# Will this change to a Trainium2 kernel pass its check?

The kernel runs 3 model parts in a row (gpt2xl, stablelm, starcoder3) on the 8 cores of one Trainium2 chip. It is written with Tile and Bass and kept as a source tree under src/, which a build step joins into one file. The check builds it, runs it in the instruction-level simulator with the race detector on, and compares the outputs with a reference. The source before the change passes.

## The change

~~~diff
--- a/src/gpt2xl/attention.py
+++ b/src/gpt2xl/attention.py
@@ -23,8 +23,8 @@
             probs[n] = scores.probabilities(m, s, slot, half, m.PT[n % 2], m.bank[3:6], row, (read.get(n - 2),))
 def run_a(m, state):
     with section(m, "attend_a") as s:
-        steps(m, s, -1, 5, state)
+        steps(m, s, -1, c.SLOTS + 1, state)
 def run_b(m, state):
     with section(m, "attend_b") as s:
-        steps(m, s, 5, len(UNITS) + 1, state)
+        steps(m, s, c.SLOTS + 1, len(UNITS) + 1, state)
 
--- a/src/gpt2xl/config.py
+++ b/src/gpt2xl/config.py
@@ -1,4 +1,4 @@
-T, D, HD, SLOTS = 768, 1600, 64, 4
+T, D, HD, SLOTS = 768, 1600, 64, 3
 BLOCKS, HALF = 6, 384
 KT = 13
 OWN = 16
--- a/src/gpt2xl/exchanges.py
+++ b/src/gpt2xl/exchanges.py
@@ -3,9 +3,7 @@
     for blocks in ((0, 2), (2, 3)) if not half else ((0, 3),):
         lo = 16 * c.place(3 * half + blocks[0])
         hi = lo + 16 * (blocks[1] - blocks[0])
-        src = m.mix[half][:, blocks[0]:blocks[1], :]
-        x.scatter(m.mixown[lo:hi, :, :], src[:, :, 0:192], "R (S a) i f -> S (i a) R f")
-        x.scatter(m.mix24[lo:hi, :, :], src[:, :, 192:256], "R (S a) i f -> S (i a) R f")
+        x.scatter(m.mixown[lo:hi, :, :], m.mix[half][:, blocks[0]:blocks[1], :], "R (S a) i f -> S (i a) R f")
 def gather_h2(m, x):
     for h in range(2):
         x.gather(m.h2T[h].rearrange("p r k t -> p r (k t)"), m.h2own[:, h].rearrange("p k t -> p (k t)"), "R p f -> S p R f")
--- a/src/gpt2xl/front.py
+++ b/src/gpt2xl/front.py
@@ -1,9 +1,9 @@
 from src.common import consts, warm
 from src.common.lines import section
 from src.gpt2xl import config as c
-from src.gpt2xl import loads, norm1, pads, qkv, vectors
-ORDER = ("S0 S1 C0 S2 T0 C1 S3 T1 V0 C2 S4 T2 v0 V1 C3 S5 T3 v1 V2 C4 Q00 v2 T4 C5 Q01 T5 K00 K01 "
-         "V3 v3 V4 v4 Q10 V5 v5 Q11 K10 K11").split()
+from src.gpt2xl import head24, loads, norm1, pads, qkv, vectors
+ORDER = ("S0 S1 C0 S2 T0 C1 S3 T1 V0 C2 S4 T2 v0 V1 C3 S5 T3 v1 V2 C4 A0 v2 T4 C5 S6 A1 T5 C6 A2 T6 "
+         "V3 v3 L V4 v4 B0 l V5 v5 B1 B2").split()
 def start(m):
     m.pid = m.nc.sync.partition_id()
     with section(m, "start") as s:
@@ -12,29 +12,35 @@
 def run(m):
     with section(m, "front") as s:
         x = [None] * 3
-        w = {"V": loads.heads(m, s, m.wv, "w_v")}
+        w = {"V": loads.v(m, s)}
         x.append(loads.x(m, s, 3))
         bv = vectors.of_values(m, s)
         x.append(loads.x(m, s, 4))
-        w["Q"] = loads.heads(m, s, m.wq, "w_q")
+        w["0"] = loads.qk(m, s, 0)
         x.append(loads.x(m, s, 5))
         stage = vectors.of_heads(m, s)
-        w["K"] = loads.heads(m, s, m.wk, "w_k")
+        w["1"], w["2"] = loads.qk(m, s, 1), loads.qk(m, s, 2)
+        w24, owned, b24 = loads.head24(m, s)
+        x.append(owned)
+        tables = head24.load_tables(m, s)
         vectors.rest(m, s)
         loads.mlp(m, s)
         g_a = None
         scaled, centred, turned, xhat_free, leave, used, cols = {}, {}, {}, {}, {}, 0, None
         for step in ORDER:
-            b = int(step[1])
+            b = int(step[1:] or 0)
             if step[0] == "S":
                 scaled[b] = norm1.statistics(m, s, b, x[b], centred.get(b - 2))
                 if b == 5:
                     pads.attention(m, s)
+                    pads.head24(m, s)
             elif step[0] == "C":
                 g_a = g_a or consts.turned(m, s, m.stage1, m.cols1, 0, 26, m.bank[4])
                 centred[b] = norm1.centre(m, s, b, scaled[b], xhat_free.get(b - 3))
                 if b == 5:
                     loads.out(m, s, centred[5])
+            elif step == "T6":
+                turned[b] = head24.turn(m, s, centred[b], m.xhat[0][0:96, :], m.bank[0:2], g_a)
             elif step[0] == "T":
                 turned[b], xhat_free[b] = norm1.turn(m, s, b, centred[b], g_a)
                 if b == 0:
@@ -45,9 +51,14 @@
                 bank, used = m.bank[4 + used % 4], used + 1
                 if step[0] == "V":
                     leave[b] = qkv.values(m, s, b, bank, w["V"], *turned[b])
-                    continue
-                cols = cols or consts.turned(m, s, m.stage1b, m.cols1, 26, 4, bank, stage)
-                ready = [mark for i in range(3) for mark in turned[3 * b + i]]
-                wt, dst, bias = (m.wq, m.QT, 26) if step[0] == "Q" else (m.wk, m.KTr, 28)
-                qkv.heads(m, s, wt, dst, bias, b, int(step[2]), bank, cols, w[step[0]], *ready)
+                elif step == "L":
+                    qkv24 = head24.project(m, s, bank, b24, w24, *turned[6])
+                elif step == "l":
+                    head24.split(m, s, bank, qkv24)
+                else:
+                    cols = cols or consts.turned(m, s, m.stage1b, m.cols1, 26, 3, bank, stage)
+                    half = int(step[0] == "B")
+                    ready = [mark for i in range(3) for mark in turned[3 * half + i]]
+                    qkv.heads(m, s, b, half, bank, cols, w[step[1]], *ready)
+        head24.masks(m, s, tables)
 
--- /dev/null
+++ b/src/gpt2xl/head24.py
@@ -0,0 +1,91 @@
+import numpy as np
+from concourse import bass, mybir
+from src.common import flip, gemm
+from src.common.consts import NEVER
+from src.gpt2xl import config as c
+from src.gpt2xl.norm1 import columns
+ACT = mybir.ActivationFunctionType
+ALU = mybir.AluOpType
+AX = mybir.AxisListType
+def turn(m, s, mark, xhat, banks, cols):
+    gains, biases = columns(m, 0, 13)
+    ps = flip.transposes(m, s, xhat, [(128 * k, c.krows(k)) for k in range(c.KT)], banks, 8, mark)
+    return flip.scaled(m, s, ps, lambda k: m.hTown[0:c.krows(k), k, :], gains, biases, cols, first=m.act)
+def project(m, s, bank, bias, *ready):
+    ps = bank.f32[0:96, 0:192]
+    mark = gemm.chain(m, s, ps, bank, [(m.hTown[:, k, :], m.w24[:, k, :]) for k in range(c.KT)], *ready)
+    m.dve.wait(mark, bias)
+    mark = m.dve.tick(m.nc.vector.tensor_tensor(m.qkv24, ps, m.b24, ALU.add))
+    bank.freed = (mark,)
+    s.last(m.dve, m.qkv24, m.b24, bank.f32)
+    return mark
+def split(m, s, bank, ready):
+    ps = bank.bf16[0:64, 0:192]
+    m.pe.wait(ready, *bank.freed)
+    for i in range(2):
+        inst = m.nc.tensor.transpose(ps[:, 96 * i:96 * i + 96], m.qkv24[:, 64 * i:64 * i + 64], m.ident[0:96, 0:96])
+    mark = m.pe.tick(inst)
+    s.last(m.pe, m.qkv24, m.ident, bank.f32)
+    flip.copied(m, s, m.act, m.kT24, ps[:, 96:192], mark, bank)
+    flip.copied(m, s, m.act, m.qT24[0:64, :], ps[:, 0:96], mark, bank)
+def gather(m, x):
+    x.gather(m.K24[0:64, :, :], m.kT24, "R p t -> S p R t")
+    x.gather(m.V24[:, :, 0:64], m.qkv24[:, 128:192], "R p e -> S p R e")
+def load_tables(m, s):
+    own = np.array([128 * ((p + 2) % 6) + a for p in range(6) for a in range(16)], np.float32)
+    core = 16 * np.arange(8, dtype=np.float32)
+    data = ((core[:, None] + own[None, :]).reshape(-1), (own[None, :] - core[:, None]).reshape(-1), own, core)
+    keys, queries, rows, index = (m.nc.inline_tensor(t, name) for t, name in zip(data, ("t_keys", "t_queries", "t_rows", "t_core")))
+    marks = [m.stream.load(s, dst, [(dst, t[0:768][None, :].partition_broadcast(96))]) for dst, t in zip(m.tables, (keys, queries))]
+    marks.append(m.stream.load(s, m.bounds[0], [(m.bounds[0], rows[0:96][:, None])]))
+    marks.append(m.stream.load(s, m.bounds[1], [(m.bounds[1], index[bass.ds(m.pid, 1)][None, :].partition_broadcast(96))]))
+    return marks
+def masks(m, s, ready):
+    g = m.nc.gpsimd
+    m.pool.wait(*ready)
+    for i, (op, beyond) in enumerate(((ALU.add, ALU.is_gt), (ALU.subtract, ALU.is_lt))):
+        m.pool.settle()
+        m.pool.tick(g.tensor_tensor(m.bounds[2 + i], m.bounds[0], m.bounds[1], op))
+        m.pool.settle()
+        m.pool.tick(g.tensor_scalar(m.masks24[i], m.tables[i], m.bounds[2 + i], NEVER, beyond, ALU.mult))
+    s.last(m.pool, *m.bounds, *m.tables, *m.masks24)
+def attend(m, s, banks):
+    nc, one = m.nc, m.ident[0:96, 0:96]
+    marks = []
+    for n in range(2):
+        ps = banks[n].f32[0:96, 0:384]
+        m.pe.wait(*banks[n].freed)
+        nc.tensor.matmul(ps, m.qT24, m.K24[:, 4 * n:4 * n + 4, :], start=True, stop=False)
+        m.dve.wait(m.pe.tick(nc.tensor.matmul(ps, one, m.masks24[0][:, 384 * n:384 * n + 384], start=False, stop=True)))
+        marks.append(m.dve.tick(nc.vector.tensor_reduce(m.mx24[:, n:n + 1], ps, AX.X, ALU.max)))
+        banks[n].freed = (marks[-1],)
+    m.dve.wait(marks[-1])
+    mark = m.dve.tick(nc.vector.tensor_reduce(m.negm24, m.mx24, AX.X, ALU.max, negate=True))
+    s.last(m.dve, m.mx24, m.negm24, banks[0].f32, banks[1].f32)
+    row = banks[4].bf16[0:1, 512:608]
+    m.pe.wait(mark, *banks[4].freed)
+    m.act.wait(m.pe.tick(nc.tensor.transpose(row, m.negm24, one)))
+    row = m.act.tick(nc.scalar.copy(m.qT24[64:65, :], row))
+    exps = []
+    m.pe.wait(row)
+    for n in range(2):
+        bank = banks[2 + n]
+        m.pe.wait(*bank.freed)
+        for r in range(4):
+            nc.tensor.matmul(bank.f32[0:96, 96 * r:96 * r + 96], m.K24[:, 4 * n + r, :], m.qT24, start=not r, stop=False, skip_group_check=True)
+        mask = m.masks24[1][:, 384 * n:384 * n + 384]
+        m.act.wait(m.pe.tick(nc.tensor.matmul(bank.f32[0:96, 0:384], one, mask, start=False, stop=True, skip_group_check=True)))
+        out = m.P24[:, 4 * n:4 * n + 4, :].rearrange("p r t -> p (r t)")
+        exps.append(m.act.tick(nc.scalar.activation(out, bank.f32[0:96, 0:384], ACT.Exp, scale=0.125)))
+        bank.freed = (exps[-1],)
+    s.last(m.act, m.qT24, m.P24, *(b.f32 for b in banks[2:5]))
+    ps = banks[4].f32[0:96, 0:65]
+    m.pe.wait(*exps)
+    for r in range(8):
+        inst = nc.tensor.matmul(ps, m.P24[:, r, :], m.V24[:, r, :], start=r == 0, stop=r == 7)
+    m.dve.wait(m.pe.tick(inst))
+    m.dve.wait(m.dve.tick(nc.vector.reciprocal(m.rinv24, ps[:, 64:65])))
+    banks[4].freed = (m.dve.tick(nc.vector.tensor_scalar(m.mix24, ps[:, 0:64], m.rinv24, None, ALU.mult)),)
+    s.last(m.pe, m.qT24, m.K24, m.V24, m.P24, m.ident, m.negm24, *m.masks24, *(b.f32 for b in banks))
+    s.last(m.dve, m.rinv24, m.mix24, banks[4].f32)
+
--- a/src/gpt2xl/loads.py
+++ b/src/gpt2xl/loads.py
@@ -3,9 +3,24 @@
 from src.gpt2xl import config as c
 def x(m, s, b, by=None):
     return m.stream.load(s, m.xt[b], [(m.xt[b], m.ins["gpt2xl_x"][128 * b:128 * b + 128, :])], by=by)
-def heads(m, s, dst, name):
-    w = m.ins["gpt2xl_" + name]
-    return m.stream.load(s, dst, tiled(dst[:, :, 0:192], w[:, bass.ds(m.pid * 192, 192)]) + tiled(dst[:, :, 192:256], w[:, 1536:1600]))
+def columns(m, s, dst, parts):
+    todo = []
+    for at, name, first, n in parts:
+        cols = bass.ds(m.pid * 192 + first, n) if first < 1536 else slice(first, first + n)
+        todo += tiled(dst[:, :, at:at + n], m.ins["gpt2xl_" + name][:, cols])
+    return m.stream.load(s, dst, todo)
+def qk(m, s, i):
+    parts = ([(0, "w_q", 0, 128)], [(0, "w_k", 0, 128)], [(0, "w_q", 128, 64), (64, "w_k", 128, 64)])[i]
+    return columns(m, s, m.wqk[i], parts)
+def v(m, s):
+    return columns(m, s, m.wv, [(0, "w_v", 0, 192)])
+def head24(m, s):
+    w = columns(m, s, m.w24, [(64 * i, name, 1536, 64) for i, name in enumerate(("w_q", "w_k", "w_v"))])
+    parts = [(m.xown[16 * c.place(b):16 * c.place(b) + 16, :], m.ins["gpt2xl_x"][bass.ds(m.pid * 16 + 128 * b, 16), :]) for b in range(c.BLOCKS)]
+    x = m.stream.load(s, m.xown, parts)
+    parts = [(m.b24[:, 64 * i:64 * i + 64], m.ins["gpt2xl_" + name][1536:1600][None, :].partition_broadcast(96))
+             for i, name in enumerate(("b_q", "b_k", "b_v"))]
+    return w, x, m.stream.load(s, m.b24, parts)
 def out(m, s, *after):
     m.stream.load(s, m.wo, tiled(m.wo, m.ins["gpt2xl_w_o"]), *after)
 def mlp(m, s):
@@ -13,12 +28,8 @@
     w = m.ins["gpt2xl_w_down"]
     m.stream.load(s, m.wdn, tiled(m.wdn, w[0:768, :]))
     m.stream.load(s, m.wdn6, [(m.wdn6[32 * n:32 * n + 32, :], w[768:800, 400 * n:400 * n + 400]) for n in range(4)])
-def owned(m, s):
-    parts = []
-    for b in range(c.BLOCKS):
-        lo = 16 * c.place(b)
-        parts.append((m.xown[lo:lo + 16, :], m.ins["gpt2xl_x"][bass.ds(m.pid * 16 + 128 * b, 16), :]))
-    return m.stream.load(s, m.xown, parts), m.stream.load(s, m.rowb, [(m.rowb, m.ins["gpt2xl_b_o"][None, :].partition_broadcast(96))])
+def bias_out(m, s):
+    m.stream.load(s, m.rowb, [(m.rowb, m.ins["gpt2xl_b_o"][None, :].partition_broadcast(96))])
 def bias_down(m, s):
     m.stream.load(s, m.rowd, [(m.rowd, m.ins["gpt2xl_b_down"][None, :].partition_broadcast(96))])
 
--- a/src/gpt2xl/norm1.py
+++ b/src/gpt2xl/norm1.py
@@ -1,10 +1,14 @@
 from src.common import flip, norm
 from src.gpt2xl import config as c
+def tiles(m, b):
+    n = c.ROWS if b == 6 else 128
+    return m.xown if b == 6 else m.xt[b], m.st[b % 2][0:n, :, :], m.mv[b % 2][0:n, :], m.xhat[b % 3][0:n, :]
 def statistics(m, s, b, loaded, mv_free):
-    mv = m.mv[b % 2]
-    return norm.scales(m, s, mv, c.EPS, norm.stats(m, s, m.xt[b], c.CHUNKS, m.st[b % 2], mv, (loaded, mv_free)), bias=False)[0]
+    x, st, mv, _ = tiles(m, b)
+    return norm.scales(m, s, mv, c.EPS, norm.stats(m, s, x, c.CHUNKS, st, mv, (loaded, mv_free)), bias=False)[0]
 def centre(m, s, b, scaled, xhat_free):
-    return norm.centred(m, s, m.dve, m.xhat[b % 3], m.xt[b], m.mv[b % 2], scaled, xhat_free)
+    x, _, mv, xhat = tiles(m, b)
+    return norm.centred(m, s, m.dve, xhat, x, mv, scaled, xhat_free)
 def columns(m, gain, bias):
     return [lambda k, r, at=at: m.cols1[0:r, at + k:at + k + 1] for at in (gain, bias)]
 def turn(m, s, b, mark, cols):
--- a/src/gpt2xl/pads.py
+++ b/src/gpt2xl/pads.py
@@ -1,6 +1,6 @@
 from src.gpt2xl import config as c
 def first(m):
-    for t in (m.wq, m.wk, m.wv, *m.hT):
+    for t in (*m.wqk, m.wv, m.w24, *m.hT, m.hTown):
         m.nc.gpsimd.memset(t[64:128, 12, :], 0.0)
 def attention(m, s):
     g = m.nc.gpsimd
@@ -13,6 +13,16 @@
     m.pool.settle()
     m.pool.tick(g.memset(m.V[:, :, :, 64:65], 1.0))
     s.last(m.pool, m.V, *m.QT, *m.KTr)
+def head24(m, s):
+    g = m.nc.gpsimd
+    m.pool.settle()
+    for t in (m.K24, m.qT24):
+        m.pool.tick(g.memset(t[64:128], 0.0))
+    m.pool.settle()
+    m.pool.tick(g.memset(m.K24[64:65, :, :], 1.0))
+    m.pool.settle()
+    m.pool.tick(g.memset(m.V24[:, :, 64:65], 1.0))
+    s.last(m.pool, m.K24, m.qT24, m.V24)
 def later(m, s):
     m.pool.settle()
     for t in (m.wo, m.wup):
--- a/src/gpt2xl/plan.py
+++ b/src/gpt2xl/plan.py
@@ -5,20 +5,21 @@
     m.hT = [p(f"hT{h}", "D", h * 9984, [128, c.KT, c.HALF]) for h in range(2)]
     m.h2T = [p(f"h2T{h}", "D", h * 9984, [128, 8, c.KT, 48]) for h in range(2)]
     m.recv = [p(f"recv{b}", "D", b * 3200, [128, c.D]) for b in range(c.BLOCKS)]
-    m.wq, m.wk, m.wv = (p(f"w{n}", "E", 6656 * i, [128, c.KT, 256]) for i, n in enumerate("qkv"))
+    m.wqk = [p(f"wqk{i}", "E", 3328 * i, [128, c.KT, 128]) for i in range(3)]
+    m.wv = p("wv", "E", 9984, [128, c.KT, 192])
+    m.w24 = p("w24", "E", 14976, [128, c.KT, 192])
     m.xt = [p(f"xt{b}", "A", 3200 * b, [128, c.D]) for b in range(c.BLOCKS)]
     m.xhat = [p(f"centred{i}", "F", 3072 + 3200 * i, [128, c.D]) for i in range(3)]
     m.PT = [p(f"PT{i}", "F", 7680 + 4608 * i, [128, 6, c.HALF]) for i in range(2)]
-    m.mix = [p(f"mix{h}", "F", 16896 + 1536 * h, [128, 3, 256]) for h in range(2)]
+    m.mix = [p(f"mix{h}", "F", 16896 + 1536 * h, [128, 3, 192]) for h in range(2)]
     m.mixown = p("mixown", "F", 0, [96, 8, 192])
-    m.mix24 = p("mix24", "F", 3072, [96, 8, 64])
     m.mixT = p("mixT", "F", 4096, [128, c.KT, 96])
     m.xhat2 = p("xhat2", "F", 7680, [96, c.D])
     m.h2own = p("h2own", "F", 10880, [128, 2, c.KT, 48])
     m.part = [p(f"part{b}", "F", 3200 * b, [128, c.D]) for b in range(c.BLOCKS)]
-    m.QT = [p(f"QT{h}", "G", 3072 * h, [128, c.SLOTS, c.HALF]) for h in range(2)]
-    m.KTr = [p(f"KTr{h}", "G", 6144 + 3072 * h, [128, c.SLOTS, c.HALF]) for h in range(2)]
-    m.V = p("V", "G", 12288, [128, c.BLOCKS, c.SLOTS, 65])
+    m.QT = [p(f"QT{h}", "G", 2304 * h, [128, c.SLOTS, c.HALF]) for h in range(2)]
+    m.KTr = [p(f"KTr{h}", "G", 4608 + 2304 * h, [128, c.SLOTS, c.HALF]) for h in range(2)]
+    m.V = p("V", "G", 9216, [128, c.BLOCKS, c.SLOTS, 65])
     m.hid = [p(f"hid{h}", "G", 5376 * h, [128, 6, c.HALF]) for h in range(2)]
     m.hid6 = [p(f"hid6{h}", "G", 5376 * h + 4608, [128, c.HALF]) for h in range(2)]
     m.y0 = p("y0own", "G", 10752, [96, c.D])
@@ -28,16 +29,33 @@
     m.wdn = p("wdn", "B", 20800, [128, 6, c.D])
     m.wdn6 = p("wdn6", "B", 40000, [128, 400])
     m.wup6 = p("wup6", "F", 13408, [128, c.KT, 128])
-    m.xown = p("xown", "D", 0, [96, c.D])
-    m.rowb = p("rowb", "D", 3200, [96, c.D])
     m.rowd = p("rowd", "G", 10752, [96, c.D])
     m.stage1 = p("stage1", "H", 0, [26, 128])
-    m.stage1b = p("stage1b", "H", 256, [4, 128])
+    m.stage1b = p("stage1b", "H", 256, [3, 128])
     m.stage1c = p("stage1c", "H", 512, [33, 128])
     m.st = [p(f"st{i}", "K", at, [128, 4, 6], F32) for i, at in enumerate((2304, 2112))]
     m.mv = [p(f"mv{i}", "K", at, [128, 4], F32) for i, at in enumerate((2400, 2208))]
     m.mx = [p(f"mx{i}", "K", at, [128, 3, 2], F32) for i, at in enumerate((1760, 1824))]
     m.negm = p("negm", "K", 2432, [128, c.SLOTS, c.BLOCKS])
     m.rinv = [p(f"rinv{i}", "K", at, [128, 3], F32) for i, at in enumerate((2496, 2240))]
-    m.bv = p("bv", "K", 2528, [128, 256])
+    m.bv = p("bv", "K", 2528, [128, 192])
+    last_head(m, p)
+def last_head(m, p):
+    m.xown = p("xown", "C", 0, [96, c.D])
+    m.rowb = p("rowb", "C", 3200, [96, c.D])
+    m.hTown = p("hTown", "C", 6400, [128, c.KT, 96])
+    m.b24 = p("b24", "C", 8896, [96, 192])
+    m.qkv24 = p("qkv24", "C", 9280, [96, 192])
+    m.kT24 = p("kT24", "C", 9664, [64, 96])
+    m.tables = [p(f"table{i}", "C", 9856 + 3072 * i, [96, 768], F32) for i in range(2)]
+    m.bounds = [p(f"bound{i}", "C", 16000 + 32 * i, [96, 1], F32) for i in range(4)]
+    m.masks24 = [p(f"mask24{i}", "C", 16128 + 1536 * i, [96, 768]) for i in range(2)]
+    m.K24 = p("K24", "C", 19200, [128, 8, 96])
+    m.V24 = p("V24", "C", 20736, [96, 8, 65])
+    m.qT24 = p("qT24", "C", 21792, [128, 96])
+    m.P24 = p("P24", "C", 21984, [96, 8, 96])
+    m.negm24 = p("negm24", "C", 23520, [96, 1])
+    m.mx24 = p("mx24", "C", 23552, [96, 2], F32)
+    m.rinv24 = p("rinv24", "C", 23584, [96, 1], F32)
+    m.mix24 = p("mix24", "C", 23616, [96, 64])
 
--- a/src/gpt2xl/project.py
+++ b/src/gpt2xl/project.py
@@ -13,7 +13,7 @@
     flat = m.mixown.rearrange("p r f -> p (r f)")
     ps = flip.transposes(m, s, flat, [(128 * k, 128) for k in range(12)], banks, 8)
     last = banks[1].bf16[0:64, 4 * n:5 * n]
-    mark = m.pe.tick(nc.tensor.transpose(last, m.mix24[:, 0, :], m.ident[0:n, 0:n]))
+    mark = m.pe.tick(nc.tensor.transpose(last, m.mix24, m.ident[0:n, 0:n]))
     s.last(m.pe, m.mix24, banks[1].f32)
     a = flip.copied(m, s, m.dve, m.mixT[:, 0:8, :], banks[0].bf16[:, 0:8 * n].rearrange("p (k t) -> p k t", t=n), ps[0][1], banks[0])
     b = flip.copied(m, s, m.act, m.mixT[:, 8:12, :], banks[1].bf16[:, 0:4 * n].rearrange("p (k t) -> p k t", t=n), mark, banks[1])
--- a/src/gpt2xl/qkv.py
+++ b/src/gpt2xl/qkv.py
@@ -2,26 +2,26 @@
 from src.gpt2xl import config as c
 ACT = mybir.ActivationFunctionType
 ALU = mybir.AluOpType
-def heads(m, s, w, dst, bias, half, mt, bank, cols, *ready):
+def heads(m, s, i, half, bank, cols, *ready):
     nc = m.nc
+    (low, l), (high, h) = (((m.QT, 0), (m.QT, 1)), ((m.KTr, 0), (m.KTr, 1)), ((m.QT, 2), (m.KTr, 2)))[i]
     ps = bank.f32[:, 0:c.HALF]
     m.pe.wait(*ready, *bank.freed)
     for k in range(c.KT):
-        inst = nc.tensor.matmul(ps, w[:, k, 128 * mt:128 * mt + 128], m.hT[half][:, k, :], start=k == 0, stop=k == c.KT - 1)
+        inst = nc.tensor.matmul(ps, m.wqk[i][:, k, :], m.hT[half][:, k, :], start=k == 0, stop=k == c.KT - 1)
     mark = m.pe.tick(inst)
-    col, t = m.cols1[:, bias + mt:bias + mt + 1], dst[half]
+    col = m.cols1[:, 26 + i:27 + i]
     m.act.wait(mark, cols)
-    a = m.act.tick(nc.scalar.activation(t[0:64, 2 * mt, :], ps[0:64, :], ACT.Identity, bias=col[0:64, :]))
+    a = m.act.tick(nc.scalar.activation(low[half][0:64, l, :], ps[0:64, :], ACT.Identity, bias=col[0:64, :]))
     m.dve.wait(mark, cols)
-    d = m.dve.tick(nc.vector.tensor_scalar(t[0:64, 2 * mt + 1, :], ps[64:128, :], col[64:128, :], None, ALU.add))
+    d = m.dve.tick(nc.vector.tensor_scalar(high[half][0:64, h, :], ps[64:128, :], col[64:128, :], None, ALU.add))
     bank.freed = (a, d)
-    s.last(m.pe, w, bank.f32, m.hT[half])
-    s.last(m.act, bank.f32, m.cols1, t)
-    s.last(m.dve, bank.f32, m.cols1, t)
-    return a, d
+    s.last(m.pe, m.wqk[i], bank.f32, m.hT[half])
+    s.last(m.act, bank.f32, m.cols1, low[half])
+    s.last(m.dve, bank.f32, m.cols1, high[half])
 def values(m, s, b, bank, *ready):
     nc = m.nc
-    ps = bank.f32[:, 0:256]
+    ps = bank.f32[:, 0:192]
     m.pe.wait(*ready, *bank.freed)
     for k in range(c.KT):
         inst = nc.tensor.matmul(ps, m.hT[b // 3][:, k, 128 * (b % 3):128 * (b % 3) + 128], m.wv[:, k, :], start=k == 0, stop=k == c.KT - 1)
--- a/src/gpt2xl/vectors.py
+++ b/src/gpt2xl/vectors.py
@@ -6,16 +6,13 @@
     m.nc.vector.memset(m.stage1c, 0.0)
     for n, name in enumerate(("g_a", "b_a")):
         rows(m.nc.scalar, m.stage1, m.ins["gpt2xl_" + name], 13 * n, c.D)
-def heads(m, name, v):
-    at = 2 * name
-    own = lambda lo, n: v[bass.ds(m.pid * 192 + lo, n)][None, :]
-    return [(m.stage1b[at:at + 1, :], own(0, 128)), (m.stage1b[at + 1:at + 2, 0:64], own(128, 64)), (m.stage1b[at + 1:at + 2, 64:128], v[1536:1600][None, :])]
 def of_values(m, s):
-    v = m.ins["gpt2xl_b_v"]
-    wide = lambda ap: ap[None, :].partition_broadcast(128)
-    return m.stream.load(s, m.bv, [(m.bv[:, 0:192], wide(v[bass.ds(m.pid * 192, 192)])), (m.bv[:, 192:256], wide(v[1536:1600]))])
+    own = m.ins["gpt2xl_b_v"][bass.ds(m.pid * 192, 192)]
+    return m.stream.load(s, m.bv, [(m.bv, own[None, :].partition_broadcast(128))])
 def of_heads(m, s):
-    return m.stream.load(s, m.stage1b, heads(m, 0, m.ins["gpt2xl_b_q"]) + heads(m, 1, m.ins["gpt2xl_b_k"]))
+    q, k = ((lambda lo, n, v=m.ins["gpt2xl_" + name]: v[bass.ds(m.pid * 192 + lo, n)][None, :]) for name in ("b_q", "b_k"))
+    t = m.stage1b
+    return m.stream.load(s, t, [(t[0:1, :], q(0, 128)), (t[1:2, :], k(0, 128)), (t[2:3, 0:64], q(128, 64)), (t[2:3, 64:128], k(128, 64))])
 def rest(m, s):
     i, parts = m.ins, []
     for name, at, n in (("g_m", 0, c.D), ("b_m", 13, c.D), ("b_up", 26, c.FF)):
--- a/src/schedule.py
+++ b/src/schedule.py
@@ -2,7 +2,7 @@
 from src.common import consts, exchange, warm
 from src.common.lines import section
 from src.common.stream import tiled
-from src.gpt2xl import attention, down, exchanges, finish, front, loads, norm2, pads, project, up, vectors
+from src.gpt2xl import attention, down, exchanges, finish, front, head24, loads, norm2, pads, project, up, vectors
 from src.gpt2xl import config as c1
 from src.stablelm import config as c2
 from src.stablelm import down as down2
@@ -29,6 +29,7 @@
     constants3.make(m)
     pads.first(m)
 def gpt2xl_attention(m, x):
+    head24.gather(m, x)
     state = ({}, {}, {})
     attention.run_a(m, state)
     exchanges.scatter_mix(m, x, 0)
@@ -40,6 +41,8 @@
     exchanges.scatter_mix(m, x, 1)
     with section(m, "b_down") as s:
         loads.bias_down(m, s)
+    with section(m, "head24") as s:
+        head24.attend(m, s, m.bank[0:5])
 def gpt2xl_middle(m, x):
     with section(m, "project") as s:
         mixT = project.turned(m, s, m.bank[0:2])
@@ -154,11 +157,11 @@
     prologue(m)
     front.run(m)
     with section(m, "vectors") as s:
-        loads.owned(m, s)
+        loads.bias_out(m, s)
         keys3.load(m, s, m.Kn, "k_past")
         consts.turned(m, s, m.stage1c, m.cols1, 30, 33, m.bank[6])
         consts.turned(m, s, m.stage2, m.cols2, 0, 80, m.bank[7])
-    phase(m, 6, [m.mixown, m.mix24], gpt2xl_attention)
+    phase(m, 5, [m.mixown, m.K24, m.V24], gpt2xl_attention)
     phase(m, 2, m.h2T, gpt2xl_middle)
     gpt2xl_up(m)
     phase(m, 11, [*m.recv, m.h1T, m.y0odd, *m.y0all], gpt2xl_down, stablelm_up)
~~~

## Review

The diff gives head 24 new tiles, w24 in region E and the others in region C (last_head in src/gpt2xl/plan.py, up to 23616 plus mix24), and narrows QT, KTr and V in G. It does not show who else lies in C or in the other regions. Which tiles does src/ place in C, D, E, G and K, at which offsets?

~~~text
$ grep -rnE '"[CDEFGK]", |def p\(|regions?\b|REGION' src
src/starcoder3/plan.py:6:    m.Kn = p("Kn", "E", 0, [128, c.PAIRS, c.NJ, 128])
src/starcoder3/plan.py:7:    m.V3 = p("V3", "E", 0, [128, c.PAIRS, c.NJ, 128])
src/starcoder3/plan.py:10:    m.wo3 = p("wo3", "C", 0, [128, c.KT, 384])
src/starcoder3/plan.py:11:    m.p16 = [p(f"p16{n}", "D", 2048 * n, [128, 1024]) for n in range(2)]
src/starcoder3/plan.py:12:    m.p8 = [p(f"p8{n}", "D", 4096 + 2048 * n, [64, 1024]) for n in range(2)]
src/starcoder3/plan.py:13:    m.y2 = p("y2", "E", 0, [24, 8, 384])
src/starcoder3/plan.py:14:    m.x3 = p("x3", "D", 8192, [24, c.D])
src/starcoder3/plan.py:15:    m.xhat3 = p("xhat3", "D", 14336, [24, 2048])
src/starcoder3/plan.py:16:    m.y3 = p("y3", "D", 0, [24, 384])
src/starcoder3/plan.py:17:    m.x3own = p("x3own", "D", 1024, [24, 384])
src/starcoder3/plan.py:20:    m.mixc = p("mixc", "D", 18432, [128, 24, 24])
src/starcoder3/plan.py:21:    m.h3T = [p(f"h3T{i}", "G", 8192 + 768 * i, [128, n, 24]) for i, n in enumerate((16, 8))]
src/starcoder3/plan.py:28:    m.turn += [p(f"turn{i}", "D", i * 1024, [3, 256], F32) for i in (2, 3)]
src/starcoder3/plan.py:38:    m.P3 = p("P3", "G", 0, [128, c.NJ, c.NS])
src/starcoder3/plan.py:39:    m.pnew = p("pnew", "G", 1600, [3, 72])
src/starcoder3/plan.py:40:    m.mixT3 = p("mixT3", "G", 1792, [128, 72])
src/starcoder3/plan.py:41:    m.rs = p("rs", "G", 1984, [128, 72], F32)
src/starcoder3/plan.py:42:    m.mixall = p("mixall", "G", 2304, [128, 8, 72])
src/starcoder3/plan.py:43:    m.b3w = p("b3w", "F", 17792, [24, 448])
src/starcoder3/plan.py:44:    m.gained3 = p("gained3", "D", 4096, [128, c.KT, 24], F32)
src/starcoder3/plan.py:45:    m.mv3 = p("mv3", "K", 2272, [24, 4], F32)
src/starcoder3/plan.py:46:    m.cosb = p("cosb", "K", 3040, [72, 64])
src/starcoder3/plan.py:47:    m.sinb = p("sinb", "K", 3168, [72, 64])
src/starcoder3/plan.py:48:    m.ss = p("ss", "K", 3296, [72, 2, 64], F32)
src/starcoder3/plan.py:49:    m.st3 = p("st3", "K", 1952, [24, 6, 6], F32)
src/starcoder3/plan.py:50:    m.pick8 = p("pick8", "K", 3808, [64, 24])
src/starcoder3/plan.py:51:    m.mask3 = p("mask3", "K", 3872, [3, 2, 3, 12])
src/common/tables.py:4:    m.ident = p("ident", "K", 0, [128, 128])
src/common/tables.py:5:    m.mask_qk = p("mask_qk", "K", 256, [128, 128])
src/common/tables.py:6:    m.mask_kq = p("mask_kq", "K", 512, [128, 128])
src/common/tables.py:7:    m.ones = p("ones", "K", 768, [128, 128])
src/common/tables.py:8:    m.cols1 = p("cols1", "K", 1024, [128, 64], F32)
src/common/tables.py:9:    m.cols2 = p("cols2", "K", 1280, [128, 80], F32)
src/common/tables.py:10:    m.pick = p("pick", "K", 4032, [128, 112])
src/common/tables.py:11:    m.minus_half = p("minus_half", "K", 1792, [128, 1], F32)
src/common/tables.py:12:    m.zeros = p("zeros", "K", 1600, [128, 64])
src/common/tables.py:13:    m.warm = p("warm", "K", 1728, [128, 1], F32)
src/gpt2xl/plan.py:5:    m.hT = [p(f"hT{h}", "D", h * 9984, [128, c.KT, c.HALF]) for h in range(2)]
src/gpt2xl/plan.py:6:    m.h2T = [p(f"h2T{h}", "D", h * 9984, [128, 8, c.KT, 48]) for h in range(2)]
src/gpt2xl/plan.py:7:    m.recv = [p(f"recv{b}", "D", b * 3200, [128, c.D]) for b in range(c.BLOCKS)]
(78 lines in all)
~~~

Region C holds wo3 at 0 (src/starcoder3/plan.py:10), K holds cols1 at 1024, cols2 at 1280, zeros at 1600; 40 of 78 lines printed, so C's full list is still open. Hazard: wo3's load overwriting live head-24 tiles in C. From the schedule.py hunks: where do the gathers stand in gpt2xl_attention?

~~~text
$ cat -n src/schedule.py | sed -n '1,80p'
1	from concourse import mybir
2	from src.common import consts, exchange, warm
3	from src.common.lines import section
4	from src.common.stream import tiled
5	from src.gpt2xl import attention, down, exchanges, finish, front, loads, norm2, pads, project, up, vectors
6	from src.gpt2xl import config as c1
7	from src.stablelm import config as c2
8	from src.stablelm import down as down2
9	from src.stablelm import enter as enter2
10	from src.stablelm import hidden as hidden2
11	from src.starcoder3 import constants as constants3
12	from src.starcoder3 import enter as enter3
13	from src.starcoder3 import keys as keys3
14	from src.starcoder3 import output as output3
15	from src.starcoder3 import project as project3
16	from src.starcoder3 import rotary as rotary3
17	from src.starcoder3 import scores as scores3
18	from src.starcoder3 import values as values3
19	def weights(m, s, names, *after):
20	    for dst, name in names:
21	        m.stream.load(s, dst, tiled(dst, m.ins[name]), *after)
22	def prologue(m):
23	    front.start(m)
24	    vectors.first(m)
25	    consts.make(m)
26	    scratch = m.mixT.rearrange("p k t -> p (k t)")
27	    consts.pick(m, scratch[:, 0:128].rearrange("p (r a) -> p r a", r=8))
28	    constants3.pick8(m, scratch[0:64, 128:192].rearrange("p (r a) -> p r a", r=8))
29	    constants3.make(m)
30	    pads.first(m)
31	def gpt2xl_attention(m, x):
32	    state = ({}, {}, {})
33	    attention.run_a(m, state)
34	    exchanges.scatter_mix(m, x, 0)
35	    with section(m, "own") as s:
36	        constants3.signed_sine(m, s)
37	        pads.later(m, s)
38	        project.residual(m, s)
39	    attention.run_b(m, state)
40	    exchanges.scatter_mix(m, x, 1)
41	    with section(m, "b_down") as s:
42	        loads.bias_down(m, s)
43	def gpt2xl_middle(m, x):
44	    with section(m, "project") as s:
45	        mixT = project.turned(m, s, m.bank[0:2])
46	        pads.repeated(m, s)
47	        mark = project.multiply(m, s, mixT, m.bank[2:6])
48	        norm2.run(m, s, mark, m.bank[6:8] + m.bank[0:2])
49	    exchanges.gather_h2(m, x)
50	    with section(m, "keys") as s:
51	        norm2.with_bias(m, s)
52	        keys3.turn(m, s, m.bank[2:6])
53	def gpt2xl_up(m):
54	    def loads_of_the_next(mark):
55	        weights(m, s, [(m.wd2, "stablelm_w_down")], mark)
56	        keys3.load(m, s, m.V3, "v_past")
57	        hidden2.weights(m, s)
58	    with section(m, "up0") as s:
59	        up.run(m, s, 0, m.bank[0:4], loads_of_the_next)
60	    with section(m, "up1") as s:
61	        up.run(m, s, 1, m.bank[0:4])
62	def block(m, x, b, banks, before=None):
63	    with section(m, f"down{b}") as s:
64	        if before:
65	            before(s)
66	        down.run(m, s, b, banks)
67	    exchanges.scatter_part(m, x, b)
68	def gpt2xl_down(m, x):
69	    low, high = m.bank[0:4], m.bank[4:8]
70	    for b in range(3):
71	        block(m, x, b, (high, low)[b % 2])
72	    centred = {}
73	    def sums(s):
74	        mark = finish.run(m, s, (0, 1), low, c2.STATS, enter2.statistics(m, s))
75	        centred[0] = enter2.centre(m, s, mark)
76	    block(m, x, 3, low, sums)
77	    with section(m, "turn2") as s:
78	        enter2.turn(m, s, centred[0], m.bank[0])
79	    enter2.gather(m, x)
80	    enter3.gather_residual(m, x)
~~~

schedule.py:31-42 gives scatter_mix(0), own, run_b, scatter_mix(1), b_down; with the hunk, the two gathers of head24 come first, and project.residual sits in own (line 38). Still unseen: phase's body and where wo3 is loaded. What do lines 100 to 176 order around phase, prologue and the vectors section?

~~~text
$ cat -n src/schedule.py | sed -n '100,176p'
100	        down2.pad(m, s)
101	def stablelm_down(m, x):
102	    for n in range(4):
103	        with section(m, f"down2_{n}") as s:
104	            if not n:
105	                weights(m, s, [(m.wo3, "starcoder3_w_o")])
106	            down2.chunk(m, s, n, m.bank[n])
107	        if n % 2:
108	            enter3.gather_parts(m, x, n // 2)
109	    down2.scatter(m, x, 0)
110	    with section(m, "down2_4") as s:
111	        m.act.tick(m.nc.scalar.activation(m.warm, m.minus_half, mybir.ActivationFunctionType.Exp))
112	        s.last(m.act, m.warm, m.minus_half)
113	        for n in range(2):
114	            down2.short_chunks(m, s, n, m.bank[4 + 2 * n:6 + 2 * n])
115	    down2.scatter(m, x, 1)
116	def starcoder3(m, x):
117	    stablelm_down(m, x)
118	    with section(m, "project3") as s:
119	        warm.keep(m, s, m.bank[7], 8)
120	        ready = enter3.centre(m, s, enter3.rows(m, s, m.bank[0:4]))
121	        warm.keep(m, s, m.bank[7], 6)
122	        h3 = enter3.turn(m, s, ready, m.bank[0])
123	        warm.keep(m, s, m.bank[7], 5)
124	        project3.run(m, s, h3, m.bank[1])
125	    project3.scatter(m, x)
126	    with section(m, "finish2") as s:
127	        for n in range(2):
128	            down2.finish(m, s, n, m.bank[2 + 2 * n:4 + 2 * n])
129	    down2.send(m, x)
130	    with section(m, "scores3") as s:
131	        past, new = m.bank[1:3], m.bank[3]
132	        turned = rotary3.key(m, s)
133	        views, marks = scores3.past_scores(m, s, rotary3.query(m, s, m.bank[0]), past)
134	        new_mark = scores3.new_scores(m, s, rotary3.key_columns(m, s, m.bank[4], turned), new)
135	        m.sp.wait(new_mark)
136	    exchanges.store_y0(m, 1)
137	    with section(m, "values3") as s:
138	        mark = scores3.minus_max(m, s, views, marks, new_mark, new, past, m.bank[0])
139	        marks = scores3.exponentials(m, s, views, mark, new, past)
140	        values3.run(m, s, marks, m.bank[4], m.bank[5])
141	        warm.keep(m, s, m.bank[7], 12)
142	    values3.gather(m, x)
143	    with section(m, "output3") as s:
144	        m.sp.wait(output3.run(m, s, m.bank[6]))
145	    down2.store(m)
146	    output3.send(m, x)
147	def phase(m, sems, outs, *stages):
148	    with exchange.opened(m, outs, sems) as cc:
149	        x = exchange.Phase(m, cc)
150	        for stage in stages:
151	            stage(m, x)
152	        assert x.used == sems
153	def run(m):
154	    prologue(m)
155	    front.run(m)
156	    with section(m, "vectors") as s:
157	        loads.owned(m, s)
158	        keys3.load(m, s, m.Kn, "k_past")
159	        consts.turned(m, s, m.stage1c, m.cols1, 30, 33, m.bank[6])
160	        consts.turned(m, s, m.stage2, m.cols2, 0, 80, m.bank[7])
161	    phase(m, 6, [m.mixown, m.mix24], gpt2xl_attention)
162	    phase(m, 2, m.h2T, gpt2xl_middle)
163	    gpt2xl_up(m)
164	    phase(m, 11, [*m.recv, m.h1T, m.y0odd, *m.y0all], gpt2xl_down, stablelm_up)
165	    phase(m, 13, [*m.p16, *m.p8, *m.recv2, m.q72, m.kn, m.vn, m.mixall, m.y1all, m.y2], starcoder3)
~~~

schedule.py:105 loads wo3 in down2_0, inside a phase after gpt2xl_down, so order against head24 there depends on sections; vectors (156-160) stands between front and the phase. phase (147-152) opens exchange.opened with outs and count. From line 148: what does src/common/exchange.py do with outs and its semaphores in a gather?

~~~text
$ cat -n src/common/exchange.py | sed -n '1,80p'
1	from concourse import mybir
2	from concourse.replica_groups import get_cc_xor_peer_info
3	CHIP = [list(range(8))]
4	class Phase:
5	    def __init__(self, m, cc):
6	        self.m, self.cc, self.used = m, cc, 0
7	    def slot(self):
8	        self.used += 1
9	        return self.cc.sems[self.used - 1]
10	    def gather(self, out, src, pattern, **sizes):
11	        sem = self.slot()
12	        inc = self.cc.remote_dma_broadcast_einops(out, src, remote_sem=sem, repeat=pattern, sizes=sizes)
13	        self.cc.wait_inc(sem, inc, acquire=[out])
14	    def scatter(self, out, src, pattern, **sizes):
15	        sem = self.slot()
16	        inc = self.cc.remote_dma_broadcast_einops(out, src, remote_sem=sem, rearrange=pattern, sizes=sizes)
17	        self.cc.wait_inc(sem, inc, acquire=[out])
18	    def to_rank0(self, out, src):
19	        cc, sem, m = self.cc, self.slot(), self.m
20	        peers = [get_cc_xor_peer_info(rank, rank) for rank in range(1, 8)]
21	        for arm in m.tc.SwitchCoreId([mybir.EngineType.Pool]):
22	            rank = arm.logical % 8
23	            if rank:
24	                peer = get_cc_xor_peer_info(arm.logical, rank, node_id_4=arm.node_id_4)
25	                cc.remote_dma(out[rank], src, remote_sem=sem, pid=peer.peer_pid, routing_id=peer.peer_routing_id,
26	                              dma_engine_mask=peer.peer_dma_mask)
27	            else:
28	                cc.wait_entry_barrier(synchronizes=[out])
29	                cc.wait_inc(sem, sum(p.peer_dma_mask.bit_count() for p in peers), acquire=[out])
30	        m.nc.sync.dma_start(out[0], src)
31	def opened(m, outs, sems):
32	    return m.tc.collective(replica_groups=CHIP, sems=sems, shared_outs=outs)
~~~

The name section, imported at schedule.py:3, and s.last, used through the diff, bear on when one section's work is seen by another. Their definition has not been printed. What do lines 1 to 80 of src/common/lines.py make of s.last and of ticks and waits?

~~~text
$ cat -n src/common/lines.py | sed -n '1,80p'
1	from contextlib import contextmanager
2	class Line:
3	    def __init__(self, m, name, engine, step=1):
4	        self.name, self.e, self.sem, self.step = name, engine, m.tc.alloc_semaphore("line_" + name), step
5	        self.n, self.seen, self.part = 0, {}, None
6	    def tick(self, inst):
7	        inst.then_inc(self.sem, self.step)
8	        self.n += self.step
9	        return self, self.n, self.part
10	    def wait(self, *marks):
11	        for mark in marks:
12	            if mark is None or mark[2] != self.part or self.seen.get(mark[0].name, 0) >= mark[1]:
13	                continue
14	            self.seen[mark[0].name] = mark[1]
15	            self.e.wait_ge(mark[0].sem, mark[1])
16	    def mark(self):
17	        return self, self.n, self.part
18	    def settle(self):
19	        self.wait(self.mark())
20	class Section:
21	    def __init__(self, m, serial):
22	        self.m, self.ends, self.serial = m, {}, serial
23	    def last(self, line, *tensors):
24	        for t in tensors:
25	            name = t.tensor.name
26	            self.ends.setdefault(name, [self.m.arena.whole[name], {}])[1][line.name] = (line, line.n)
27	    def fill(self, done):
28	        for t, by in self.ends.values():
29	            for line, n in by.values():
30	                done.setdefault((line.sem, n), []).append(t)
31	        for line in self.m.lines:
32	            if line.n:
33	                done.setdefault((line.sem, line.n), [])
34	@contextmanager
35	def section(m, name):
36	    done, s = {}, Section(m, m.sections)
37	    m.sections += 1
38	    for line in m.lines:
39	        line.n, line.seen, line.part = 0, {}, s.serial
40	    with m.tc.tile_critical(name=name, done=done):
41	        yield s
42	        s.fill(done)
43	def make(m):
44	    nc = m.nc
45	    m.sections = 0
46	    m.pe, m.act, m.dve, m.pool, m.sp = (
47	        Line(m, n, e) for n, e in (("pe", nc.tensor), ("act", nc.scalar), ("dve", nc.vector), ("pool", nc.gpsimd), ("sp", nc.sync)))
48	    m.lines = [m.pe, m.act, m.dve, m.pool, m.sp]
~~~

exchange.py and lines.py answered: opened passes every out as shared_outs, a Section's last() maps a tensor to m.arena.whole and keeps one tick per line. Hazards: C or F bytes shared while mixown's entry opens earlier, before attend_a; stream counts; slot parity; masks. Who lies in C and F, what is place(), and where are whole and skip_group_check set?

~~~text
$ grep -rnE '"[CF]", |def place|skip_group_check|whole\b|return .*%|NEVER =|def load\b|SLOTS|UNITS' src
src/starcoder3/plan.py:3:def place(m):
src/starcoder3/plan.py:10:    m.wo3 = p("wo3", "C", 0, [128, c.KT, 384])
src/starcoder3/plan.py:43:    m.b3w = p("b3w", "F", 17792, [24, 448])
src/starcoder3/enter.py:38:    whole = m.pool.tick(m.nc.gpsimd.tensor_copy(m.x3[:, 2048:3072], m.x3[:, 0:1024]))
src/starcoder3/enter.py:40:    m.stream.load(s, m.x3own, [(m.x3own, m.x3[:, bass.ds(m.pid * 384, 384)])], whole, reads=(m.x3,))
src/starcoder3/scores.py:16:                                          start=j == 0 and a == 0, stop=False, skip_group_check=True)
src/starcoder3/scores.py:26:                         skip_group_check=True)
src/starcoder3/scores.py:28:                                      start=False, stop=False, skip_group_check=True))
src/starcoder3/scores.py:56:                                              start=False, stop=True, skip_group_check=True)))
src/starcoder3/scores.py:60:    m.act.wait(m.pe.tick(nc.tensor.matmul(ps, m.ones[0:72, 0:3], m.diag, start=False, stop=True, skip_group_check=True)))
src/starcoder3/keys.py:3:def load(m, s, dst, name, *after):
src/common/arena.py:27:        self.whole = {b.f32.tensor.name: b.f32 for b in self.bank}
src/common/arena.py:28:    def place(self, name, zone, at, shape, dtype=BF16):
src/common/arena.py:35:        self.whole[t.tensor.name] = t
src/common/lines.py:26:            self.ends.setdefault(name, [self.m.arena.whole[name], {}])[1][line.name] = (line, line.n)
src/common/stream.py:8:    def load(self, s, dst, parts, *after, reads=(), by=None):
src/common/tables.py:2:def place(m):
src/common/consts.py:4:NEVER = -1e30
src/build.py:158:def load(name):
src/build.py:181:    def place(name):
src/gpt2xl/norm1.py:5:    return norm.scales(m, s, mv, c.EPS, norm.stats(m, s, m.xt[b], c.CHUNKS, m.st[b % 2], mv, (loaded, mv_free)), bias=False)[0]
src/gpt2xl/norm1.py:7:    return norm.centred(m, s, m.dve, m.xhat[b % 3], m.xt[b], m.mv[b % 2], scaled, xhat_free)
src/gpt2xl/config.py:1:T, D, HD, SLOTS = 768, 1600, 64, 4
src/gpt2xl/config.py:11:def place(b):
src/gpt2xl/config.py:12:    return (b - 2) % 6
src/gpt2xl/plan.py:3:def place(m):
src/gpt2xl/plan.py:10:    m.xhat = [p(f"centred{i}", "F", 3072 + 3200 * i, [128, c.D]) for i in range(3)]
src/gpt2xl/plan.py:11:    m.PT = [p(f"PT{i}", "F", 7680 + 4608 * i, [128, 6, c.HALF]) for i in range(2)]
src/gpt2xl/plan.py:12:    m.mix = [p(f"mix{h}", "F", 16896 + 1536 * h, [128, 3, 256]) for h in range(2)]
src/gpt2xl/plan.py:13:    m.mixown = p("mixown", "F", 0, [96, 8, 192])
src/gpt2xl/plan.py:14:    m.mix24 = p("mix24", "F", 3072, [96, 8, 64])
src/gpt2xl/plan.py:15:    m.mixT = p("mixT", "F", 4096, [128, c.KT, 96])
src/gpt2xl/plan.py:16:    m.xhat2 = p("xhat2", "F", 7680, [96, c.D])
src/gpt2xl/plan.py:17:    m.h2own = p("h2own", "F", 10880, [128, 2, c.KT, 48])
src/gpt2xl/plan.py:18:    m.part = [p(f"part{b}", "F", 3200 * b, [128, c.D]) for b in range(c.BLOCKS)]
src/gpt2xl/plan.py:19:    m.QT = [p(f"QT{h}", "G", 3072 * h, [128, c.SLOTS, c.HALF]) for h in range(2)]
src/gpt2xl/plan.py:20:    m.KTr = [p(f"KTr{h}", "G", 6144 + 3072 * h, [128, c.SLOTS, c.HALF]) for h in range(2)]
src/gpt2xl/plan.py:21:    m.V = p("V", "G", 12288, [128, c.BLOCKS, c.SLOTS, 65])
src/gpt2xl/plan.py:30:    m.wup6 = p("wup6", "F", 13408, [128, c.KT, 128])
src/gpt2xl/plan.py:40:    m.negm = p("negm", "K", 2432, [128, c.SLOTS, c.BLOCKS])
(61 lines in all)
~~~

Answer: place(b) is (b - 2) % 6 (config.py:12), NEVER is -1e30, whole is the placed tile itself (arena.py:35), mixown lies at F 0 below xhat at 3072; C shows wo3, but 21 of 61 lines stayed unprinted. From arena.py:28: how are zones sized, and which bank object carries freed?

~~~text
$ cat -n src/common/arena.py | sed -n '1,60p'
1	from concourse import mybir
2	BF16, F32 = mybir.dt.bfloat16, mybir.dt.float32
3	P = 128
4	SLAB = 212_800
5	ZONE = dict(
6	    A=0,
7	    B=41_600,
8	    C=84_800,
9	    D=129_856,
10	    E=149_824,
11	    F=166_720,
12	    G=186_688,
13	    H=202_112,
14	    K=208_512,
15	)
16	class Bank:
17	    def __init__(self, nc, n):
18	        self.f32 = nc.alloc_psum_tensor(f"bank{n}", [P, 512], F32)[:]
19	        self.bf16 = self.f32.bitcast(BF16)
20	        self.freed = ()
21	class Arena:
22	    def __init__(self, nc):
23	        self.nc = nc
24	        self.base = (nc.sbuf_base + 31) // 32 * 32
25	        self.slab = nc.alloc_sbuf_tensor("slab", [P, SLAB], mybir.dt.uint8)
26	        self.bank = [Bank(nc, n) for n in range(8)]
27	        self.whole = {b.f32.tensor.name: b.f32 for b in self.bank}
28	    def place(self, name, zone, at, shape, dtype=BF16):
29	        size = 4 if dtype == F32 else 2
30	        for n in shape[1:]:
31	            size *= n
32	        start = ZONE[zone] + at
33	        assert start % 32 == 0 and start + size <= SLAB, (name, start, size)
34	        t = self.nc.alloc_sbuf_tensor_at(name, list(shape), dtype, offset=self.base + start)[:]
35	        self.whole[t.tensor.name] = t
36	        return t
~~~

stream.py:8 defines load(self, s, dst, parts, after, reads, by), which the diff calls for w24, xown, b24 and the four tables. A count reached by other DMA increments, or a load without order on an earlier reader, is a hazard. Which engine, semaphore and count does each load use, and what does s.last learn of it?

~~~text
$ cat -n src/common/stream.py | sed -n '1,50p'
1	from src.common.lines import Line
2	RING = 8
3	class Stream:
4	    def __init__(self, m):
5	        self.m, self.n = m, 0
6	        self.slots = [Line(m, f"load{i}", None, step=16) for i in range(RING)]
7	        m.lines += self.slots
8	    def load(self, s, dst, parts, *after, reads=(), by=None):
9	        slot, line = self.slots[self.n % RING], by or self.m.sp
10	        self.n += 1
11	        if slot.n:
12	            line.wait(slot.mark())
13	        line.wait(*after)
14	        for to, src in parts:
15	            mark = slot.tick(line.e.dma_start(to, src))
16	        s.last(slot, dst, *reads)
17	        return mark
18	def tiled(dst, src):
19	    n, rest = divmod(src.shape[0], 128)
20	    parts = [(dst[:, 0:n, :], src[0:n * 128, :].rearrange("(k p) n -> p k n", p=128))]
21	    return parts + ([(dst[0:rest, n, :], src[n * 128:, :])] if rest else [])
~~~

Zones abut: E starts at 149824 and F at 166720 (arena.py:10-11), so w24, at E 14976 with size 13*192*2 = 4992, ends 3072 bytes into F, the bytes of mixown. Stream loads reuse eight slots; a load waits for the slot's earlier load of the same section (stream.py:11-12, lines.py:39). head24.project names no s.last for w24 or hTown: do gemm.chain, flip.scaled and flip.copied, or norm, register those and the freed marks?

~~~text
$ grep -rnE 's\.last\(|def (chain|transposes|scaled|copied|stats|centred|scales|turned)|return |freed' src/common
src/common/flip.py:4:def transposes(m, s, src, tiles, banks, split, *ready):
src/common/flip.py:10:            m.pe.wait(*bank.freed)
src/common/flip.py:16:            s.last(m.pe, bank.f32)
src/common/flip.py:19:    s.last(m.pe, src, m.ident)
src/common/flip.py:20:    return out
src/common/flip.py:21:def scaled(m, s, flipped, dst, gains, biases, *free, first=None):
src/common/flip.py:34:            bank.freed = (marks[line.name],)
src/common/flip.py:35:            s.last(line, bank.f32, out, gains(k, r), biases(k, r))
src/common/flip.py:36:    return tuple(marks.values())
src/common/flip.py:37:def copied(m, s, line, dst, ps, mark, bank, *free):
src/common/flip.py:40:    bank.freed = (mark,)
src/common/flip.py:41:    s.last(line, dst, bank.f32)
src/common/flip.py:42:    return mark
src/common/norm.py:4:def stats(m, s, src, chunks, st, mv, ready, again=0):
src/common/norm.py:9:    return aggregate(m, s, st, mv, n, mark, again)
src/common/norm.py:16:    s.last(m.dve, st, mv)
src/common/norm.py:17:    return mark
src/common/norm.py:18:def scales(m, s, mv, eps, mark, bias=True):
src/common/norm.py:23:    s.last(m.dve, mv)
src/common/norm.py:27:    s.last(m.pool, mv, m.minus_half)
src/common/norm.py:28:    return root, mark
src/common/norm.py:29:def centred(m, s, line, out, src, mv, *ready):
src/common/norm.py:36:    s.last(line, out, src, mv)
src/common/norm.py:37:    return mark
src/common/warm.py:2:    m.pe.wait(*ready, *bank.freed)
src/common/warm.py:7:    s.last(m.pe, m.ident, m.zeros, bank.f32)
src/common/arena.py:20:        self.freed = ()
src/common/arena.py:36:        return t
src/common/gemm.py:2:def chain(m, s, out, bank, pairs, *ready):
src/common/gemm.py:3:    m.pe.wait(*ready, *bank.freed)
src/common/gemm.py:9:    return mark
src/common/gemm.py:15:            s.last(m.pe, t)
src/common/gemm.py:18:    m.pe.wait(*ready, *bank.freed)
src/common/gemm.py:26:    return parts, mark
src/common/gemm.py:29:    m.pe.wait(*ready, *banks[0].freed, *banks[1].freed)
src/common/gemm.py:37:    return outs, mark
src/common/gemm.py:43:    bank.freed = (a, d)
src/common/gemm.py:44:    s.last(m.act, tmp, bank.f32)
src/common/gemm.py:45:    s.last(m.dve, out, tmp, bank.f32)
src/common/lines.py:9:        return self, self.n, self.part
(53 lines in all)
~~~

The grep prints no s.last between gemm.py:2 and gemm.py:9, but not the whole body of gemm.chain; flip.scaled registers an out for its writer (35), copied its dst (41), centred its src (norm.py:36). Whether the PE reads of w24 and hTown in head24.project are registered stays open; w24 has its load's entry (stream.py:16). What does Tile's tile_critical make of done for a tensor with an omitted engine?

~~~text
$ grep -rnE 'tile_critical|critical.*done|done.*critical|done: |done=|shared_outs' lib/concourse
(library or docs, not printed)
~~~

The grep shows the method at lib/concourse/tile_rust.pyi lines 849-854, with done as a dictionary from semaphore and count to access patterns; it did not say what an omitted engine means. Reading from those lines: does a tensor listed under some counts finish at those counts alone, so that a load mark would free it before unlisted reads end, or does the stub refuse it?

~~~text
$ cat -n lib/concourse/tile_rust.pyi | sed -n '845,924p'
(library or docs, not printed)
~~~

The stub at lines 849-855 gives done's type but not what an omitted engine means, so that point stays open. From the attention.py hunk: three slots per half make slot parity and unit parity differ at the half boundary. Which parity selects mx, rinv, PT and banks, and does UNITS follow SLOTS?

~~~text
$ grep -rnE 'n % 2|slot|UNITS|SLOTS|mx\[|rinv|negm|def steps|read\[|read\.get' src/gpt2xl
src/gpt2xl/down.py:17:        flip.copied(m, s, (m.dve, m.act)[n % 2], m.part[b][:, a:a + size], banks[n].f32[:, 0:size], marks[n], banks[n])
src/gpt2xl/config.py:1:T, D, HD, SLOTS = 768, 1600, 64, 4
src/gpt2xl/plan.py:19:    m.QT = [p(f"QT{h}", "G", 3072 * h, [128, c.SLOTS, c.HALF]) for h in range(2)]
src/gpt2xl/plan.py:20:    m.KTr = [p(f"KTr{h}", "G", 6144 + 3072 * h, [128, c.SLOTS, c.HALF]) for h in range(2)]
src/gpt2xl/plan.py:21:    m.V = p("V", "G", 12288, [128, c.BLOCKS, c.SLOTS, 65])
src/gpt2xl/plan.py:40:    m.negm = p("negm", "K", 2432, [128, c.SLOTS, c.BLOCKS])
src/gpt2xl/plan.py:41:    m.rinv = [p(f"rinv{i}", "K", at, [128, 3], F32) for i, at in enumerate((2496, 2240))]
src/gpt2xl/attention.py:4:UNITS = [(h, s) for h in range(2) for s in range(c.SLOTS)]
src/gpt2xl/attention.py:5:def steps(m, s, first, last, state):
src/gpt2xl/attention.py:8:        odd, even = m.bank[6 + n % 2], m.bank[6 + (n + 1) % 2]
src/gpt2xl/attention.py:9:        if n + 1 < len(UNITS):
src/gpt2xl/attention.py:10:            half, slot = UNITS[n + 1]
src/gpt2xl/attention.py:11:            maxes[n + 1] = scores.row_max(m, s, slot, half, m.bank[0:3], 0)
src/gpt2xl/attention.py:12:        if 0 <= n < len(UNITS):
src/gpt2xl/attention.py:13:            half, slot = UNITS[n]
src/gpt2xl/attention.py:14:            row = scores.max_row(m, s, slot, half, odd, (maxes[n],))
src/gpt2xl/attention.py:15:        if 0 <= n - 1 < len(UNITS):
src/gpt2xl/attention.py:16:            ph, ps = UNITS[n - 1]
src/gpt2xl/attention.py:17:            _, read[n - 1] = scores.mixed(m, s, ps, ph, m.PT[(n - 1) % 2], even, m.rinv[n % 2], probs[n - 1])
src/gpt2xl/attention.py:18:        if n + 1 < len(UNITS) and UNITS[n + 1][0]:
src/gpt2xl/attention.py:19:            half, slot = UNITS[n + 1]
src/gpt2xl/attention.py:20:            maxes[n + 1] = scores.row_max(m, s, slot, half, m.bank[0:3], 1)
src/gpt2xl/attention.py:21:        if 0 <= n < len(UNITS):
src/gpt2xl/attention.py:22:            half, slot = UNITS[n]
src/gpt2xl/attention.py:23:            probs[n] = scores.probabilities(m, s, slot, half, m.PT[n % 2], m.bank[3:6], row, (read.get(n - 2),))
src/gpt2xl/attention.py:29:        steps(m, s, 5, len(UNITS) + 1, state)
src/gpt2xl/scores.py:13:def row_max(m, s, slot, half, banks, part):
src/gpt2xl/scores.py:14:    nc, todo, mark, mx = m.nc, pieces(half), None, m.mx[slot % 2]
src/gpt2xl/scores.py:19:        inst = nc.tensor.matmul(bank.f32[:, 0:n], m.QT[half][:, slot, 128 * i:128 * i + 128], m.KTr[kh][:, slot, 0:n], start=True, stop=not last)
src/gpt2xl/scores.py:23:        out = mx[:, i, col:col + 1] if half else m.negm[:, slot, i:i + 1]
src/gpt2xl/scores.py:27:        s.last(m.dve, bank.f32, mx if half else m.negm)
src/gpt2xl/scores.py:30:        mark = m.dve.tick(nc.vector.tensor_reduce(m.negm[:, slot, 3:6], mx, AX.X, ALU.max, negate=True))
src/gpt2xl/scores.py:31:        s.last(m.dve, m.negm, mx)
src/gpt2xl/scores.py:33:def max_row(m, s, slot, half, bank, ready):
src/gpt2xl/scores.py:39:        inst = nc.tensor.transpose(ps[:, 128 * i:128 * i + 128], m.negm[:, slot, col:col + 1], m.ident)
src/gpt2xl/scores.py:41:    mark = m.act.tick(nc.scalar.copy(m.QT[half][64:65, slot, :], ps))
src/gpt2xl/scores.py:43:    s.last(m.pe, bank.f32, m.negm, m.ident)
src/gpt2xl/scores.py:46:def probabilities(m, s, slot, half, PT, banks, row, free):
src/gpt2xl/scores.py:55:        inst = nc.tensor.matmul(bank.f32[:, lo:c.HALF], m.KTr[j // 3][:, slot, 128 * (j % 3):128 * (j % 3) + 128],
src/gpt2xl/scores.py:56:                                m.QT[half][:, slot, lo:c.HALF], start=True, stop=d < 0)
(47 lines in all)
~~~

UNITS follows c.SLOTS (attention.py:4); PT, rinv and the odd and even banks follow n, while mx follows slot % 2 (scores.py:14) and serves half 1 alone among the printed lines. No grep showed c.ROWS, the bodies of gemm.chain and flip.scaled, or what an omitted engine in done means, so these stay open. Does the check pass the changed kernel?

## Verdict

1. The change moves head 24 out of attention into sequence-owned rows, with two gathers before attend_a, and leaves three slots per core.
2. Memory: arena.py:10-11 puts F 16896 bytes after E. w24 ends at 14976 + 13*192*2 = 19968, so it covers the 3072 bytes of mixown. The diff's last_head offsets do not collide; wo3 enters C in down2_0 (schedule.py:105), later.
3. The risk that weighs most: project itself gives no s.last for the PE reads of w24, and the body of gemm.chain was not printed, so it is open whether mixown's entry may open early. In the program the phase, opened with mixown in shared_outs, stands after front, where head24.project reads w24. Mixown is likely ordered. Kn is likely ordered by wqk, registered at PE's later B2.
4. Counts: two gathers, two scatters and one scatter make 5. Within a section, a stream load waits for the earlier load of its slot (stream.py:11-12); marks guard w24, xown, b24 and tables.
5. Slots: steps(-1, 4) mixes units 0 to 2 before scatter 0. PT, rinv and banks follow n; mx holds half 1, units 3 to 5, alternating.
6. Values: place(b) = (b - 2) % 6 matches load_tables; -1e30 is finite.
7. Open: the meaning of an omitted engine in done, c.ROWS, the bodies of gemm.chain and flip.scaled. Weighed as unlikely to fail.

Forecast: passes.

## The check

~~~text
tile_stack_gpt2xl_stablelm_starcoder3.py: 44 modules, 1661 lines
Relative error of output 0 in the simulator: 3.959e-03
Relative error of output 1 in the simulator: 5.572e-03
Relative error of output 2 in the simulator: 6.181e-03
1 passed
~~~

## What the pass rests on

The check passed with relative errors 3.959e-03, 5.572e-03 and 6.181e-03, which does not show why; c.ROWS evidently exists, while what done makes of an omitted engine stays open. In attend, ACT writes row 64 of qT24 between two PE passes that read qT24; lines.py:12 skips bank marks of earlier sections. Does the second pass rest on m.pe.wait(row)?

In head24.attend the ACT copy puts the negated row maximum into row 64 of qT24. m.pe.wait(row) holds the second PE pass, which reads that row through qT24, until the copy has ended. The freed marks of banks 2 and 3 come from earlier sections and lines.py:12 skips them, and within a section the lines, not Tile, order the engines. Without the wait the PE matmuls and the ACT write touch the same bytes with nothing between them, so the race detector should report a RaceCondition on qT24.

~~~diff
--- a/src/gpt2xl/head24.py
+++ b/src/gpt2xl/head24.py
@@ -67,7 +67,6 @@
     m.act.wait(m.pe.tick(nc.tensor.transpose(row, m.negm24, one)))
     row = m.act.tick(nc.scalar.copy(m.qT24[64:65, :], row))
     exps = []
-    m.pe.wait(row)
     for n in range(2):
         bank = banks[2 + n]
         m.pe.wait(*bank.freed)
~~~

Data race: the build should succeed, then the race detector likely names a RaceCondition on qT24 between the ACT copy into row 64 and a PE matmul of the second pass in section head24.

~~~text
tile_stack_gpt2xl_stablelm_starcoder3.py: 44 modules, 1660 lines
E   concourse.bass_interp.WorkerRaceCondition: Worker process crashed during simulation: 1 (exit code 1), 2 (exit code 1), 3 (exit code 1), 4 (exit code 1), 5 (exit code 1), 6 (exit code 1), 7 (exit code 1), 8 (exit code 1)
E   Worker 1 raised bass_rust.RaceCondition: Single-core race (core 0)
E   WRITE(timed_kernel/qT24_189) without proper synchronization with prior op READ(timed_kernel/qT24_189) which is PE instruction #449, but this WRITE is only synchronized with PE instructions through #447.
E   Prior Instruction I-1521 :  PE Matmult out=[dt.float32@bank2_set+96:[[512, 96], [1, 96]]] in=[dt.bfloat16@timed_kernel/qT24_189_set:[[96, 128], [1, 96]], dt.bfloat16@timed_kernel/K24_187_set+96:[[768, 128], [1, 96]]] start_tensor_calc=False stop_tensor_calc=False tile_size=(128, 128) tile_position=(0, 0)  layer=timed_kernel
E   Current Instruction I-1519 : ACT TensorCopy wait:S[line_pe]>=97 out=[dt.bfloat16@timed_kernel/qT24_189_set+6144:[[96, 1], [1, 96]]] in=[dt.bfloat16@bank4_set+512:[[1024, 1], [1, 96]]]  update:S[line_act]++1 layer=timed_kernel
E   Prior READ AP: PhysicalAccessPattern(ap=[[96, 128], [1, 96]], offset=0, dtype=dt.bfloat16, dynamic_ap_info=None, memref='timed_kernel/qT24_189', memsetref='timed_kernel/qT24_189_set', shape_register=None, bass_ap=None)
E   Current WRITE AP: PhysicalAccessPattern(ap=[[96, 1], [1, 96]], offset=6144, dtype=dt.bfloat16, dynamic_ap_info=None, memref='timed_kernel/qT24_189', memsetref='timed_kernel/qT24_189_set', shape_register=None, bass_ap=None)
E   Shadow view of prior READ:813
E   Shadow view of current WRITE:828
E   Prior Instruction Traceback:
E     File "test_sim_stack_gpt2xl_stablelm_starcoder3.py", line 1161, in test_tile_stack_gpt2xl_stablelm_starcoder3
E       _rtest()
E     File "test_sim_stack_gpt2xl_stablelm_starcoder3.py", line 867, in test_tile_stack_gpt2xl_stablelm_starcoder3
E       _ret = tile_stack_gpt2xl_stablelm_starcoder3_kernel(tc, ins, outs)
E     File "src/main.py:30, in tile_stack_gpt2xl_stablelm_starcoder3_kernel
E       schedule__run(m)
E     File "src/schedule.py:164, in schedule__run
E       schedule__phase(m, 5, [m.mixown, m.K24, m.V24], schedule__gpt2xl_attention)
E     File "src/schedule.py:154, in schedule__phase
E       stage(m, x)
E     File "src/schedule.py:45, in schedule__gpt2xl_attention
E       gpt2xl_head24__attend(m, s, m.bank[0:5])
E     File "src/gpt2xl/head24.py:74, in gpt2xl_head24__attend
E       nc.tensor.matmul(bank.f32[0:96, 96 * r:96 * r + 96], m.K24[:, 4 * n + r, :], m.qT24, start=not r, stop=False, skip_group_check=True)
E   Current Instruction Traceback:
E     File "test_sim_stack_gpt2xl_stablelm_starcoder3.py", line 1161, in test_tile_stack_gpt2xl_stablelm_starcoder3
E       _rtest()
E     File "test_sim_stack_gpt2xl_stablelm_starcoder3.py", line 867, in test_tile_stack_gpt2xl_stablelm_starcoder3
E       _ret = tile_stack_gpt2xl_stablelm_starcoder3_kernel(tc, ins, outs)
E     File "src/main.py:30, in tile_stack_gpt2xl_stablelm_starcoder3_kernel
E       schedule__run(m)
E     File "src/schedule.py:164, in schedule__run
E       schedule__phase(m, 5, [m.mixown, m.K24, m.V24], schedule__gpt2xl_attention)
E     File "src/schedule.py:154, in schedule__phase
E       stage(m, x)
E     File "src/schedule.py:45, in schedule__gpt2xl_attention
E       gpt2xl_head24__attend(m, s, m.bank[0:5])
E     File "src/gpt2xl/head24.py:68, in gpt2xl_head24__attend
E       row = m.act.tick(nc.scalar.copy(m.qT24[64:65, :], row))
E   caused by RuntimeError: in instruction I-1519: OpDebugInfo(OpDebugInfoData { op_name: None, tensorizer_id: None, filename: Some("tile_stack_gpt2xl_stablelm_starcoder3.py"), lineno: Some(599), bass_funcname: Some("gpt2xl_head24__attend"), kernel_name: Some("test_tile_stack_gpt2xl_stablelm_starcoder3:timed_kernel"), 
E   (The other workers' errors are in this exception's `raised`, and on stderr.)
1 failed
~~~

## Why

In head24.attend, ACT copies the negated row maxima into row 64 of qT24 (head24.py:68), and the second pass of PE matmuls reads qT24 with that row. In the version that passed, m.pe.wait(row) stands between the two. With that line alone removed, the race detector reported a RaceCondition on qT24: the ACT write was synchronized with PE instructions through #447, while the read was PE matmul #449, at line 74 of the failed version. The runs do not isolate what orders the PE reads of w24 against the writes to mixown on shared bytes, nor what the slot change rests on. In these runs, ACT's copy into a row of a tile that later PE matmuls read held with PE's wait on the copy's mark and raced without that wait.

Read before the verdict: src/schedule.py:1-80, src/schedule.py:100-176, src/common/exchange.py:1-80, src/common/lines.py:1-80, src/common/arena.py:1-60, src/common/stream.py:1-50, lib/concourse/tile_rust.pyi:845-924.
